# Will this change to a Trainium2 kernel pass its check?

The kernel runs 3 model parts in a row (dino, conformer, roberta) on the 8 cores of one Trainium2 chip. It is written with Tile and Bass and kept as a source tree under src/, which a build step joins into one file. The check builds it, runs it in the instruction-level simulator with the race detector on, and compares the outputs with a reference. The source before the change passes.

## The change

~~~diff
--- a/src/roberta/attention.py
+++ b/src/roberta/attention.py
@@ -3,6 +3,7 @@
 from src.common.matmul import Sums, accumulate, side_by_side
 from src.common.names import ACTF, BF16, F32, P
 from src.common.softmax import highest
+from src.common.sync import unordered
 from src.common.turn import copy, repeat, scale_shift
 from src.roberta.config import COLS, DH, DL, H, KD, KO, T, VP, col, half
 from src.roberta.traffic import send
@@ -13,7 +14,7 @@
         self.kT = k.at("acts").tile([P, 4, T], BF16, name="kT")
         self.v = k.v_tiles[layer % 2]
         self.ps, self.mT, self.pT, self.mix, self.mixT = {}, {}, {}, {}, {}
-        self.sums = [Sums(k.nc, COLS) for _ in range(2)]
+        self.sums, self.v_evacuated = [Sums(k.nc, COLS) for _ in range(2)], []
     def index(self, X, on_act):
         if self.layer:
             return X
@@ -31,7 +32,10 @@
         ps, X = self.ps["v", X], self.index(X, on_act)
         v = self.v[:, X : X + 1] if self.layer else self.v[:, bass.ds(X, 1)]
         dst = v[:, :, :, 0:DH].rearrange("p o h e -> p (o h) e")
-        copy(self.k.nc, dst, ps[:].rearrange("p (h e) -> p h e", h=H), on_act)
+        evacuated = copy(self.k.nc, dst, ps[:].rearrange("p (h e) -> p h e", h=H), on_act)
+        for other in self.v_evacuated:
+            unordered(self.k.tc, evacuated, other, "the other half")
+        self.v_evacuated.append(evacuated)
         self.k.release(ps)
     def chunk(self, name, kk, c):
         return self.k.qkv(self.layer, name, kk, slice(P * c, P * (c + 1)))
--- a/src/roberta/layer.py
+++ b/src/roberta/layer.py
@@ -38,7 +38,6 @@
     steps("dnB30 dnB31 dnB32 dnB33 fuB3 fcB0 faB2 faB3 fgB@a")
     finish_b(k, steps.norm(1, 1))
 def layers(k, send_input, beside, stores):
-    k.nc.vector.memset(k.scratch[:], 0.0)
     k.send_input, steps = send_input, None
     for layer in range(NL):
         steps = LayerSteps(k, layer, steps)
@@ -62,13 +61,13 @@
 def prefetch(k, after):
     k.params = Params(k)
     k.params.load(k.nc.gpsimd)
+    k.scratch = k.at("vectors").tile([P, 1], F32, name="scratch")
     selector(k)
     k.burst_to("w_v", 0, 0, depth=2, after=after)
 def begin(k, x_in, there, landings):
     k.enter("begin")
     k.x_in = x_in
     k.stream.hold(there)
-    k.scratch = k.at("vectors").tile([P, 1], F32, name="scratch")
     k.x_T, k.y_T = (k.at("xT").tile([P, KD, T], BF16, name=n) for n in ("x_T", "y_T"))
     k.v_tiles = [k.at("v").tile([P, 2, H, VP], BF16, name=f"v{i}") for i in range(2)]
     k.negm_tiles = [k.at("negm").tile([P, P], BF16, name=f"negm{i}") for i in range(4)]
--- a/src/roberta/params.py
+++ b/src/roberta/params.py
@@ -1,4 +1,5 @@
 from src.common.columns import BroadcastRows, Columns
+from src.common.elementwise import add
 from src.common.names import ALU, BF16, P
 from src.common.turn import copy
 from src.roberta.config import D, DL, KD, KF, NL, feat
@@ -42,6 +43,8 @@
             self.raw.broadcast(t[:], p, 3)
         self._add_raw_rows()
         self.raw.broadcast(self.in_shift[:], 0, 3)
+        self.k.nc.gpsimd.memset(self.k.scratch[:], 0.0)
+        add(self.k.nc, self.k.scratch[:], self.k.scratch[:], self.k.scratch[:], self.k.nc.gpsimd)
     def broadcast_rows(self, site, layer):
         for i, (what, p) in enumerate((("g", (64, 96)[site]), ("s", (0, 32)[site]))):
             at = (4 * layer + 2 * site + i) * 2 * D
--- a/src/roberta/steps.py
+++ b/src/roberta/steps.py
@@ -74,11 +74,11 @@
 FIRST = """
     TA0 cA0@a TA1 cA1 kA0 TA2 cA2@a TA3 cA3 kA1 kA2 kA3 KeA0@a KeA1 qA0 qA1 TB0 cB0@a TB1 cB1 qA2 TB2 cB2@a TB3 cB3 qA3
     QeA0@a QeA1 rt0
-    kB0 kB1 kB2 kB3 KeB0@a KeB1 rt1 rsA qB0 qB1 qB2 qB3 QeB1@a QeB0@a SA1 MA1 SA0 VA0 VB0 VA1 VB1 VB2 mTA1 MA0 mTA0 mcA0 SB0 MB0
-    STA0 PA0 mcA1@a VB3 VA2 VA3 VeA@a STA1 PA1 SB1 VeB PVA0 DA0 mTB0 mcB0 PVA1 xTA0 xcA0@a STB0 PB0 RA1 DA1
-    xTA1 xcA1 RA0 OA10 OA11 uA1@a OA0 OA1 uA0@a MB1 mTB1 mcB1 PVB0 STB1 PB1 DB0 xTB0 xcB0@a rsB aA1 z2 PVB1 DB1
-    RB1 z1 w14 ry z1 xTB1 xcB1@a OB10 OB11 uB1@a RB0 OB0 OB1 uB0@a gelu aA0 gA nA0 tA0 nA1 tA1 eA4@a tA2 eA0 eA6
-    eA1 eA7 eA2 eA3 upA eA5@a yA0 yA1 yA2 geA4 geA5 geA6 geA0 geA1 geA7 yA3 geA12 geA8 geA9 geA2 geA3 geA13
+    kB0 kB1 kB2 kB3 KeB0@a KeB1 rt1 rsA rsB qB0 qB1 qB2 qB3 QeB1@a QeB0@a VA0 SA1 MA1 SA0 VB0 VA1 VB1 VB2 mTA1 MA0 mTA0 mcA0
+    SB0 MB0 STA0 PA0 mcA1@a VB3 VA2 VA3 VeA@a STA1 PA1 SB1 VeB PVA0 DA0 mTB0 mcB0 PVA1 RA1 xTA0 xcA0@a STB0 PB0 DA1 RA0
+    xTA1 xcA1 OA10 OA11 uA1@a OA0 OA1 uA0@a MB1 mTB1 mcB1 PVB0 STB1 PB1 DB0 xTB0 xcB0@a z2 PVB1 DB1 aA1
+    RB1 z1 w14 xTB1 xcB1@a OB10 OB11 uB1@a RB0 OB0 OB1 uB0@a gelu aA0 gA@p nA0 tA0 nA1 tA1 eA4@a tA2 eA0 eA6
+    eA1 eA7 eA2 eA3 upA ry eA5@a yA0 yA1 yA2 geA4 geA5 geA6 geA0 geA1 geA7 yA3 geA12 geA8 geA9 geA2 geA3 geA13
     geA10 geA14 geA15 geA11
 """
 ATTENTION = """
~~~

## Review

The diff moves the scratch tile and its memset, loosens the order of the two V evacuations, and reorders the FIRST list in src/roberta/steps.py with a new gA@p suffix. Which methods do steps such as ry, rsB, rt0 and gA run, and what do the suffixes @a and @p change?

~~~text
$ cat -n src/roberta/steps.py | sed -n '1,75p'
1	from src.common.names import ACTF
2	from src.common.steps import Steps
3	from src.roberta.attention import Attention
4	from src.roberta.ffn import Ffn
5	from src.roberta.norm import Norm
6	from src.roberta.start import input_T, input_T_read, output_rows, rows_times_gain, start_residual
7	TABLES = {"exp": ACTF.Exp, "gelu": ACTF.Gelu_apprx_tanh, "sqrt": ACTF.Sqrt}
8	class LayerSteps(Steps):
9	    def __init__(self, k, layer, prev):
10	        self.k, self.layer, self.prev = k, layer, prev
11	        self.att, self.ffn = Attention(k, layer), Ffn(k, layer)
12	        self.norms = {}
13	    def norm(self, site, X):
14	        if (site, X) not in self.norms:
15	            self.norms[site, X] = Norm(self.k, site, self.layer, X)
16	        return self.norms[site, X]
17	    def ffn_side(self):
18	        return self if self.ffn.started or self.prev is None else self.prev
19	    def step(self, kind, X, n, engine):
20	        k, att, ffn, on_act = self.k, self.att, self.ffn, engine == "a"
21	        if kind in TABLES:
22	            return k.nc.scalar.preload_act_table(TABLES[kind])
23	        if kind in ("a", "g", "n", "t", "e", "r", "fa", "fz", "fc", "fg", "fn", "ft", "fe", "fr"):
24	            site = int(kind[0] == "f")
25	            owner = self.ffn_side() if site else self
26	            return self.norm_step(owner.norm(site, X), kind[-1], n, on_act, engine)
27	        return {
28	            "w": lambda: k.burst(n, after=k.last_pe),
29	            "z": lambda: k.warm_bank(n),
30	            "T": lambda: input_T(k, X, n),
31	            "c": lambda: input_T_read(k, X, n, on_act),
32	            "k": lambda: att.qk_piece("w_k", X, n),
33	            "q": lambda: att.qk_piece("w_q", X, n),
34	            "rt": lambda: rows_times_gain(k, n),
35	            "rs": lambda: start_residual(k, X),
36	            "ry": lambda: output_rows(k),
37	            "V": lambda: att.v_mm(X, (2 * n, 2 * n + 1)),
38	            "Ve": lambda: att.v_evac(X, on_act),
39	            "K": lambda: att.qk_mm("w_k", X, (n,)),
40	            "Q": lambda: att.qk_mm("w_q", X, (n,)),
41	            "Ke": lambda: att.qk_evac("w_k", X, n, on_act),
42	            "Qe": lambda: att.qk_evac("w_q", X, n, on_act),
43	            "S": lambda: att.scores(X, n),
44	            "M": lambda: att.row_max(X, n),
45	            "mT": lambda: att.max_T(X, n),
46	            "mc": lambda: att.max_T_evac(X, n, on_act),
47	            "ST": lambda: att.probs_mm(X, n),
48	            "P": lambda: att.probs_exp(X, n),
49	            "PV": lambda: att.values(X, n),
50	            "D": lambda: att.divide(X, n),
51	            "xT": lambda: att.mix_T(X, n),
52	            "xc": lambda: att.mix_T_evac(X, n, on_act),
53	            "R": lambda: att.o_residual(X, n),
54	            "O": lambda: att.o_mm(X, n // 10, n % 10),
55	            "u": lambda: att.o_send(X, n, on_act),
56	            "up": lambda: ffn.up_first(X),
57	            "y": lambda: ffn.up_second(X, n),
58	            "ge": lambda: ffn.gelu_four(X, *divmod(n, 4)),
59	            "dn": lambda: ffn.down_mm(X, n // 10, range(4 * (n % 10), 4 * (n % 10) + 4)),
60	            "DN": lambda: ffn.down_both(X, range(4 * n, 4 * n + 4)),
61	            "fu": lambda: self.ffn_side().ffn.down_send(X, n),
62	        }[kind]()
63	    def norm_step(self, norm, kind, n, on_act, engine):
64	        return {
65	            "e": lambda: norm.evacuate(n, on_act),
66	            "r": lambda: norm.residual(self.k.nc.gpsimd if engine == "p" else self.k.nc.vector),
67	            "a": lambda: norm.add(n),
68	            "z": lambda: norm.sum(n),
69	            "c": lambda: norm.count(n),
70	            "g": lambda: norm.aggregate_last() if on_act else norm.aggregate(engine == "p"),
71	            "n": lambda: norm.normalize(n),
72	            "t": lambda: norm.transpose(n),
73	        }[kind]()
74	FIRST = """
75	    TA0 cA0@a TA1 cA1 kA0 TA2 cA2@a TA3 cA3 kA1 kA2 kA3 KeA0@a KeA1 qA0 qA1 TB0 cB0@a TB1 cB1 qA2 TB2 cB2@a TB3 cB3 qA3
~~~

The step table sends V, Ve, RA, D and O to src/roberta/attention.py methods. Which tiles do the V and Ve steps allocate and release, and what does v_evac do in full?

~~~text
$ cat -n src/roberta/attention.py | sed -n '1,80p'
1	import concourse.bass as bass
2	from src.common.elementwise import add, multiply
3	from src.common.matmul import Sums, accumulate, side_by_side
4	from src.common.names import ACTF, BF16, F32, P
5	from src.common.softmax import highest
6	from src.common.turn import copy, repeat, scale_shift
7	from src.roberta.config import COLS, DH, DL, H, KD, KO, T, VP, col, half
8	from src.roberta.traffic import send
9	class Attention:
10	    def __init__(self, k, layer):
11	        self.k, self.layer = k, layer
12	        self.qT = k.at("acts").tile([P, 4, T], BF16, name="qT")
13	        self.kT = k.at("acts").tile([P, 4, T], BF16, name="kT")
14	        self.v = k.v_tiles[layer % 2]
15	        self.ps, self.mT, self.pT, self.mix, self.mixT = {}, {}, {}, {}, {}
16	        self.sums = [Sums(k.nc, COLS) for _ in range(2)]
17	    def index(self, X, on_act):
18	        if self.layer:
19	            return X
20	        own = self.k.program.index("scalar" if on_act else "vector")
21	        return own.other if X else own.side
22	    def tokens(self, X, on_act):
23	        return half(X) if self.layer else bass.ds(self.index(X, on_act) * P, P)
24	    def v_mm(self, X, kks=range(KD)):
25	        k = self.k
26	        if kks[0] == 0:
27	            self.ps["v", X] = k.bank([P, DL])
28	        x, w = lambda kk: k.x_T[:, kk, half(X)], lambda kk: k.qkv(self.layer, "w_v", kk, slice(0, DL))
29	        k.last_pe = accumulate(k.nc, self.ps["v", X][:], x, w, kks, first=kks[0] == 0, last=kks[-1] == KD - 1)
30	    def v_evac(self, X, on_act):
31	        ps, X = self.ps["v", X], self.index(X, on_act)
32	        v = self.v[:, X : X + 1] if self.layer else self.v[:, bass.ds(X, 1)]
33	        dst = v[:, :, :, 0:DH].rearrange("p o h e -> p (o h) e")
34	        copy(self.k.nc, dst, ps[:].rearrange("p (h e) -> p h e", h=H), on_act)
35	        self.k.release(ps)
36	    def chunk(self, name, kk, c):
37	        return self.k.qkv(self.layer, name, kk, slice(P * c, P * (c + 1)))
38	    def qk_mm(self, name, X, chunks=range(4)):
39	        k = self.k
40	        for c in chunks:
41	            g, i = divmod(c, 2)
42	            if i == 0:
43	                self.ps[name, X, g] = k.bank([P, 2, P])
44	            ps = self.ps[name, X, g]
45	            w, x = lambda kk: self.chunk(name, kk, c), lambda kk: k.x_T[:, kk, half(X)]
46	            k.last_pe = accumulate(k.nc, ps[:, i, :], w, x, range(KD))
47	    def qk_piece(self, name, X, q):
48	        k = self.k
49	        if q == 0:
50	            for g in range(2):
51	                self.ps[name, X, g] = k.bank([P, 2, P])
52	        slots = [self.ps[name, X, g][:, i, :] for g in range(2) for i in range(2)]
53	        for kk in (2 * q, 2 * q + 1):
54	            w, x = lambda kk, c: self.chunk(name, kk, c), lambda kk: k.x_T[:, kk, half(X)]
55	            k.last_pe = side_by_side(k.nc, slots, 2, w, x, kk, range(KD))
56	    def qk_evac(self, name, X, g, on_act):
57	        k, ps = self.k, self.ps[name, X, g]
58	        dst, bias = (self.qT, "b_q") if name == "w_q" else (self.kT, "b_k")
59	        cs, qkv, tokens = slice(2 * g, 2 * g + 2), k.params.qkv, self.tokens(X, on_act)
60	        if on_act:
61	            for i in range(2):
62	                c = 2 * g + i
63	                scale_shift(k.nc, dst[:, c, tokens], ps[:, i, :], None, qkv(bias, self.layer, s=c), on_act)
64	        else:
65	            both = repeat(qkv.cols[:, cs, qkv.at[bias] + self.layer], P)
66	            add(k.nc, dst[:, cs, tokens], ps[:], both)
67	        k.release(ps)
68	    def scores(self, X, g):
69	        k = self.k
70	        s = self.ps["s", X, g] = k.bank([P, 2, 2, T], n=2)
71	        for pair in range(2):
72	            for par in range(2):
73	                rows = slice(64 * par, 64 * (par + 1))
74	                c = 2 * g + pair
75	                k.mm(s[:, par, pair, :], self.qT[rows, c, half(X)], self.kT[rows, c, :], True, True)
76	    def row_max(self, X, g):
77	        s, m = self.ps["s", X, g], self.k.negm_tiles[2 * X + g]
78	        highest(self.k.nc, m[:, 0:4], s[:].rearrange("p a b r -> p (a b) r"), negate=True)
79	        copy(self.k.nc, m[:, 64:68], m[:, 0:4])
80	        self.k.release(s)
~~~

The diff adds a gpsimd memset and add on k.scratch inside src/roberta/params.py. Which function is that, and which tiles surround it?

~~~text
$ cat -n src/roberta/params.py | sed -n '1,80p'
1	from src.common.columns import BroadcastRows, Columns
2	from src.common.names import ALU, BF16, P
3	from src.common.turn import copy
4	from src.roberta.config import D, DL, KD, KF, NL, feat
5	from src.roberta.plan import RING
6	NORMS = ("g_a", "b_a", "g_m", "b_m")
7	INPUT = ("g_in", "b_in")
8	class Params:
9	    def __init__(self, k):
10	        self.k, self.rows = k, {}
11	        per_layer = lambda names: [(name, NL) for name in names]
12	        self.qkv = Columns(k, per_layer(("b_q", "b_k", "b_v")), "qkv", [slice(P * c, P * (c + 1)) for c in range(4)], DL)
13	        ktiles = [feat(site, kk) for site in range(2) for kk in range(KD)]
14	        self.norms = Columns(k, [*per_layer(NORMS), *((name, 1) for name in INPUT)], "norms", ktiles, D)
15	        self.up = Columns(k, [("b_up", NL * KF)], "up")
16	        for block in (self.norms, self.qkv, self.up):
17	            block.make(k.at("vectors"))
18	    def _slab(self, i, shape, name, at=0):
19	        region, first = RING[i]
20	        return self.k.arena.region(region).tile(shape, BF16, name=name, at=first + at)
21	    def load(self, eng):
22	        ins, whole = self.k.ins, lambda name, ap: [ap[:].unsqueeze(0) if name in INPUT else ap[:, :]]
23	        self.qkv.load(self._slab(1, self.qkv.rows_shape(), "qkv_rows"), eng, source=whole)
24	        self.raw = BroadcastRows(self.k, self._slab(0, [P, 4, D], "raw"))
25	        self.raw.load(0, 3, ins["b_o"][0:1, :])
26	        self.norms.load(self._slab(1, self.norms.rows_shape(), "norm_rows", 1024), eng, source=whole)
27	        for p, name in ((0, "b_a"), (32, "b_m"), (64, "g_a"), (96, "g_m")):
28	            self.raw.load(p, 0, ins[name][:, :])
29	        for p, name in zip((64, 96), INPUT):
30	            self.raw.load(p, 3, ins[name][:].unsqueeze(0))
31	        in_chunks = lambda name, ap: [ap[:, :].rearrange("l (c m) -> (l c) m", m=P)]
32	        self.up.load(self._slab(1, self.up.rows_shape(), "up_rows", 3072), eng, source=in_chunks)
33	    def _add_raw_rows(self):
34	        self.raw.load(0, 3, self.k.ins["b_in"][:].unsqueeze(0), ALU.add)
35	        self.raw.load(0, 0, self.k.ins["b_down"][:, :], ALU.add)
36	        self.raw.load(32, 0, self.k.ins["b_o"][1:NL, :], ALU.add)
37	    def broadcast_input_rows(self):
38	        self.in_gain, self.in_bias, self.in_shift = (
39	            self.k.at("in_rows").tile([P, D], BF16, name=f"in_{name}") for name in ("gain", "bias", "shift")
40	        )
41	        for t, p in ((self.in_gain, 64), (self.in_bias, 96)):
42	            self.raw.broadcast(t[:], p, 3)
43	        self._add_raw_rows()
44	        self.raw.broadcast(self.in_shift[:], 0, 3)
45	    def broadcast_rows(self, site, layer):
46	        for i, (what, p) in enumerate((("g", (64, 96)[site]), ("s", (0, 32)[site]))):
47	            at = (4 * layer + 2 * site + i) * 2 * D
48	            t = self.k.at("rows").tile([P, D], BF16, name=f"row_{what}{site}{layer}", at=at)
49	            self.raw.broadcast(t[:], p, layer)
50	            self.rows.setdefault((site, layer), []).append(t)
51	    def turn(self, bank):
52	        at, blocks = 0, (self.norms, self.qkv, self.up)
53	        for block in blocks:
54	            block.turn(bank[:, at:])
55	            at += len(block.slices) * block.pitch
56	        def store():
57	            for block in blocks:
58	                copy(self.k.nc, block.cols[:], block.turned, on_act=True)
59	        return store
60	    def of_input(self, kk):
61	        return [self.norms(name, s=KD + kk) for name in INPUT]
62	    def gain(self, site, layer, kk):
63	        return self.norms(NORMS[2 * site], layer, s=KD * site + kk)
64	    def shift(self, site, layer, kk):
65	        return self.norms(NORMS[2 * site + 1], layer, s=KD * site + kk)
~~~

The diff imports unordered from src/common/sync.py. What does it do with the later and earlier instructions?

~~~text
$ cat -n src/common/sync.py | sed -n '1,60p'
1	from concourse import mybir
2	SYNC = mybir.DependencyInfo(mybir.DependencyClass.Sync, mybir.DependencyReason.DATA)
3	def follow(tc, later, earlier, reason):
4	    tc.add_manual_dep(later.ins, earlier.ins.name, SYNC, reason=reason)
5	def unordered(tc, later, earlier, reason):
6	    tc.declare_no_dep(later.ins, earlier.ins, reason=reason)
7	def apart(tc, inst, group, reason):
8	    tc.declare_no_dep(inst.ins, group=group, reason=reason)
9	    tc.add_to_no_dep_group(group, inst.ins)
10	class Count:
11	    def __init__(self, program, name):
12	        self.sem, self.n = program.semaphore(name), 0
13	    def mark(self, inst):
14	        inst.then_inc(self.sem, 1)
15	        self.n += 1
16	        return self.n
17	class Waits:
18	    def __init__(self, engine):
19	        self.engine, self.seen = engine, {}
20	    def reach(self, count, n):
21	        if n > self.seen.get(count, 0):
22	            self.engine.wait_ge(count.sem, n)
23	            self.seen[count] = n
24	class SideJobs:
25	    def __init__(self, program, pe, dve):
26	        self.pe, self.dve, self.n, self.open = pe, dve, 0, False
27	        self.filled, self.stored = Count(program, "side_filled"), Count(program, "side_stored")
28	    def do(self, matmuls, store, own_bank=False):
29	        for _ in self.in_pieces((matmuls,), store, own_bank):
30	            pass
31	    def in_pieces(self, pieces, store, own_bank=False):
32	        if not own_bank:
33	            self.pe.reach(self.stored, self.n)
34	        pieces, self.open = [*pieces], True
35	        for piece in pieces[:-1]:
36	            piece()
37	            yield
38	        self.open = False
39	        self.filled.mark(pieces[-1]())
40	        self.n += 1
41	        self.dve.reach(self.filled, self.n)
42	        self.stored.mark(store())
43	        yield
44	class Pipeline:
45	    def __init__(self, program, banks, readers=None):
46	        self.program, self.banks = program, banks
47	        self.readers = [Waits(engine) for engine in readers or [program.nc.scalar]]
48	        self.filled = Count(program, "filled")
49	        self.emptied = [Count(program, f"emptied{i}") for i in range(len(self.readers))]
50	        self.done = {}
51	    def when_filled(self, n, *tiles):
52	        self.done.setdefault((self.filled.sem, n), []).extend(tiles)
53	    def when_emptied(self, n, *tiles, reader=0):
54	        self.done.setdefault((self.emptied[reader].sem, n), []).extend(tiles)
55	    def run(self, jobs, fill, empty, reader=lambda job: 0, name=None):
56	        pe, freed = Waits(self.program.nc.tensor), []
57	        with self.program.tc.tile_critical(name=name, done=self.done):
58	            for n, job in enumerate(jobs):
59	                if n >= self.banks:
60	                    pe.reach(*freed[n - self.banks])
~~~

The step table imports input_T, output_rows, rows_times_gain and start_residual from src/roberta/start.py. Which tiles do they read, write, allocate and release?

~~~text
$ cat -n src/roberta/start.py | sed -n '1,80p'
1	import concourse.bass as bass
2	from src.common.elementwise import add, multiply
3	from src.common.names import BF16, P
4	from src.common.turn import repeat, scale_shift
5	from src.roberta.config import D, DH, VP, feat, half
6	def selector(k):
7	    k.sel = k.at("sel").tile([P, 4, P], BF16, name="sel")
8	    for par in range(2):
9	        rows = slice(64 * par, 64 * (par + 1))
10	        k.nc.vector.tensor_copy(k.sel[rows, :, :], repeat(k.const.ident[rows, 64 * par : 64 * par + 4], P))
11	def start(k):
12	    nc = k.nc
13	    k.burst(22)
14	    for t in k.v_tiles:
15	        nc.gpsimd.memset(t[:, :, :, DH:VP], 1.0)
16	    for t in k.negm_tiles:
17	        nc.gpsimd.memset(t[:], 0.0)
18	    k.warm_bank(5)
19	def input_T(k, X, q):
20	    ps = k.x_ps[X, q] = k.bank([P, 2, P], BF16)
21	    for j in range(2):
22	        k.transpose(ps[:, j, :], k.x_in[:, X, feat(1, 2 * q + j)], k.const.ident[:])
23	def input_T_read(k, X, q, on_act):
24	    for j in range(2):
25	        gain, shift = k.params.of_input(2 * q + j)
26	        scale_shift(k.nc, k.x_T[:, 2 * q + j, half(X)], k.x_ps[X, q][:, j, :], gain, shift, on_act)
27	    k.release(k.x_ps[X, q])
28	def rows_times_gain(k, i):
29	    if i == 0:
30	        k.scaled_rows = k.at("out_rows").tile([P, 2, D], BF16, name="scaled_rows")
31	    multiply(k.nc, k.scaled_rows[:, i, :], k.x_in[:, i, :], k.params.in_gain[:])
32	def start_residual(k, X):
33	    res, index = k.at("res").tile([P, D], BF16, name="res", tag="res"), k.program.index("vector")
34	    rows = k.scaled_rows[:, bass.ds(index.other if X else index.side, 1), :].rearrange("p o d -> p (o d)")
35	    add(k.nc, res[:], rows, k.params.in_shift[:])
36	    k.res[0, X] = res
37	def output_rows(k):
38	    k.out_rows = k.at("out_rows").tile([P, D], BF16, name="out_rows")
39	    add(k.nc, k.out_rows[:], k.scaled_rows[:, 0, :], k.params.in_bias[:])
40	    k.send_input(k.out_rows[:])
~~~

Scratch hazard: Params.broadcast_input_rows now writes k.scratch, which prefetch allocates. Which places in src/ define prefetch, begin, at, enter and release, and which call prefetch and begin?

~~~text
$ grep -rnE 'def (at|enter|release|copy|add|aggregate|qkv|burst|burst_to|warm_bank|prefetch|begin|layers|tile)\(|\.(prefetch|begin|layers)\(|prefetch\(|begin\(' src
src/main.py:41:        conformer_stages.prefetch(conformer, after=dino.last_hidden)
src/main.py:50:                conformer, ahead=lambda after: roberta_stages.prefetch(roberta, after),
src/main.py:53:        roberta_stages.begin(roberta, conformer.x_next, conformer.x_there, conformer.y.landings)
src/main.py:55:            roberta_stages.layers(
src/dino/layer.py:44:def release(k):
src/dino/project.py:74:def prefetch(k):
src/dino/project.py:127:            "lp": lambda: prefetch(k),
src/common/turn.py:8:def copy(nc, out, src, on_act=False):
src/common/arena.py:26:    def tile(self, shape, dtype, name, bufs=None, tag=None, at=None):
src/common/arena.py:63:    def enter(self, stage):
src/common/arena.py:86:    def release(self, t):
src/common/stream.py:46:    def tile(self, key):
src/common/stream.py:74:    def burst(self, n, depth, after=None):
src/common/stream.py:90:    def burst_to(self, key, **how):
src/common/elementwise.py:4:def add(nc, out, a, b, engine=None):
src/common/matmul.py:32:    def begin(self, i, bank):
src/common/matmul.py:35:    def add(self, i, lhs, rhs, ks=(0,), last=False):
src/common/program.py:40:    def at(self, region):
src/common/program.py:42:    def enter(self, stage):
src/common/program.py:57:    def burst_to(self, *key, **how):
src/roberta/norm.py:13:    def add(self, ch):
src/roberta/norm.py:23:    def aggregate(self, on_pool=False):
src/roberta/layer.py:40:def layers(k, send_input, beside, stores):
src/roberta/layer.py:62:def prefetch(k, after):
src/roberta/layer.py:67:def begin(k, x_in, there, landings):
src/roberta/plan.py:52:    def warm_bank(self, n):
src/roberta/plan.py:56:    def burst(self, quarters, **how):
src/roberta/plan.py:58:    def qkv(self, layer, name, kk, cols):
src/roberta/attention.py:140:        sums.begin(ch, self.ps["o", X, ch])
src/roberta/ffn.py:13:    def _begin(self):
src/roberta/ffn.py:19:        self._begin()
src/roberta/ffn.py:65:            self.sums[X].begin(ch, self.ps[X, ch])
src/conformer/norm.py:30:    def begin(self, i):
src/conformer/norm.py:31:        super().begin(i, self.bank_of(i))
src/conformer/layer.py:15:def prefetch(c, after):
src/conformer/layer.py:21:    dst, use = mlp.up_begin(banks)
src/conformer/layer.py:108:def release(c, rows):
src/conformer/mlp.py:23:    def up_begin(self, banks):
src/conformer/mlp.py:85:        self.own.begin(i, self.c.psum1(f"{self.name}_own{i}"))
src/conformer/project.py:51:        sums.begin(0, c.psum1(f"vacc{lo}"))
(44 lines in all)
~~~

Hazards: scratch's bytes, V reads losing a wait, PSUM bank and res slot waits. Where does src/roberta/plan.py place vectors, res, out_rows, in_rows and banks, for which stages, with how many buffers?

~~~text
$ cat -n src/roberta/plan.py | sed -n '1,80p'
1	from src.common.arena import Banks, bank_rows, rows
2	from src.common.exchange import Block
3	from src.common.names import P
4	from src.common.program import Layer
5	from src.common.stream import Load, k_tiles
6	from src.roberta.config import D, DL, F, KD, LAST_PART, NL, TEXTS
7	SLAB = 8192
8	STAGES = ("roberta.begin", "roberta.first", "roberta.rest")
9	REGIONS = rows(
10	    "roberta",
11	    ("slabs0", 175936, 4 * SLAB, "conformer.mlp2", "rest"),
12	    ("slabs1", 114784, 6 * SLAB, "conformer.mlp2", "rest"),
13	    ("slabs2", 28256, 4 * SLAB, "begin", "rest"),
14	    ("vectors", 2560, 1280, "conformer.mlp2", "rest"),
15	    ("xT", 3840, 8192, "begin", "rest"),
16	    ("res", 12032, 6144, "begin", "rest", 3),
17	    ("small", 18176, 4416, "begin", "rest", 2),
18	    ("prob", 22592, 4096, "begin", "rest", 2),
19	    ("sel", 26688, 1024, "conformer.mlp2", "rest"),
20	    ("negm", 173184, 1024, "begin", "rest"),
21	    ("in_rows", 71264, 3 * 2048, "conformer.mlp2", "begin"),
22	    ("out_rows", 77408, 3 * 2048, "begin", "begin"),
23	    ("rows", 61024, 12 * 2048, "first", "rest"),
24	    ("acts", 85600, 12288, "begin", "rest"),
25	    ("recv", 97888, 8192, "begin", "rest"),
26	    ("zn", 106080, 4096, "begin", "rest", 2),
27	    ("z", 110176, 4096, "begin", "rest", 2),
28	    ("v", 163936, 4224, "begin", "rest"),
29	    ("u", 208704, 4096, "begin", "rest"),
30	)
31	BANKS = bank_rows("roberta", ("any", 0, 8, "begin", "rest"))
32	ARRIVALS = [(site, half, ch) for site in range(2) for half in range(2) for ch in range(2)] + [(1, 1, 3)]
33	DONES = [(half, ch) for half in range(2) for ch in range(2)] + [(1, 3)]
34	ROWS = [(0, 0), (1, 4), (1, 5)]
35	ROW_SEMS = [("rows", X, ch, text) for X, ch in ROWS for text in (range(TEXTS) if ch == LAST_PART else (None,))]
36	BLOCK = Block(*ARRIVALS, *DONES, *ROW_SEMS, "rows_sent", "out")
37	RING = [(f"roberta.slabs{j}", i * SLAB) for j, n in enumerate((4, 6, 4)) for i in range(n)]
38	USES = {"w_k": 64, "w_q": 64, "w_v": 16, "w_o": 16, "w_up": 64, "w_down": 16}
39	class Roberta(Layer):
40	    def __init__(self, *args):
41	        super().__init__(*args, landings=len(ROWS))
42	        self.u, self.res, self.fin, self.x_ps = {}, {}, {}, {}
43	        self.banks = Banks(self.at("any"))
44	        self.bank, self.release = self.banks.take, self.banks.release
45	        self.last_pe = None
46	    def mm(self, out, lhsT, rhs, start, stop, **kwargs):
47	        self.last_pe = self.nc.tensor.matmul(out, lhsT=lhsT, rhs=rhs, start=start, stop=stop, **kwargs)
48	        return self.last_pe
49	    def transpose(self, out, in_, identity):
50	        self.last_pe = self.nc.tensor.transpose(out, in_, identity)
51	        return self.last_pe
52	    def warm_bank(self, n):
53	        ps = self.bank([P, 512])
54	        self.last_pe = self.warm(ps[:], n)
55	        self.release(ps)
56	    def burst(self, quarters, **how):
57	        self.stream.go(self.stream.amount(quarters), **how)
58	    def qkv(self, layer, name, kk, cols):
59	        return self.weight(name, layer, 0, piece=kk // 2)[:, kk, cols]
60	    def o(self, layer, kk, cols):
61	        return self.weight("w_o", layer, 0, piece=kk)[:, kk, cols]
62	    def up(self, layer, kk, c):
63	        return self.weight("w_up", layer, kk // 2, piece=kk % 2)[:, kk % 2, P * c : P * (c + 1)]
64	    def down(self, layer, kk, cols):
65	        return self.weight("w_down", layer, kk // 4, piece=kk % 4)[:, kk % 4, cols]
66	def pieces_of(k, layer, name, s):
67	    src = k.ins[name][layer, :, :]
68	    if name in ("w_o", "w_up", "w_down"):
69	        n = {"w_o": 4, "w_up": 2, "w_down": 4}[name]
70	        return k_tiles(src, 1, n * s, n)
71	    view = src.rearrange("(q p j) n -> q p (j n)", q=4, p=P)
72	    part = lambda t, q: t[:, 2 * q : 2 * q + 2, :].rearrange("p j n -> p (j n)")
73	    return [(lambda t, q=q: part(t, q), view[q, :, :]) for q in range(4)]
74	def loads(k):
75	    turn = 2
76	    for layer in range(NL):
77	        for name, slabs in (("w_k", 1), ("w_q", 1), ("w_v", 1), ("w_o", 1), ("w_up", 4), ("w_down", 4)):
78	            for s in range(slabs):
79	                shape = {"w_o": [P, 4, D], "w_up": [P, 2, F], "w_down": [P, 4, D]}.get(name, [P, KD, DL])
80	                place, pieces = RING[turn % len(RING)], pieces_of(k, layer, name, s)
~~~

Lines 43 and 44 take and release banks through Banks of src/common/arena.py. How does take pick a bank or pair, does the class assert when none is free, and how does release order the list?

~~~text
$ cat -n src/common/arena.py | sed -n '73,110p'
73	class Banks:
74	    def __init__(self, region):
75	        self.region = region
76	        self.free = list(range(8))
77	        self.held = {}
78	    def take(self, shape, dtype=F32, n=1):
79	        starts = [b for b in self.free if n == 1 or (b % 2 == 0 and b + 1 in self.free)]
80	        first = min(starts, key=lambda b: max(self.free.index(b + i) for i in range(n)))
81	        for i in range(n):
82	            self.free.remove(first + i)
83	        t = self.region.tile(shape, dtype, name=f"b{first}", at=first * BANK)
84	        self.held[id(t)] = (t, range(first, first + n))
85	        return t
86	    def release(self, t):
87	        self.free.extend(self.held.pop(id(t))[1])
88	    def reorder(self):
89	        ((_, (held,)),) = self.held.values()
90	        self.free.sort(key=lambda b: (b // 2 != held // 2, b))
~~~

src/roberta/plan.py gives res three slots (line 16), in_rows and out_rows only early stages (21, 22), and Banks.take fails on an empty choice. What do the later attention methods, mix_T, o_residual, o_mm, o_send, divide, take and release?

~~~text
$ cat -n src/roberta/attention.py | sed -n '76,155p'
76	    def row_max(self, X, g):
77	        s, m = self.ps["s", X, g], self.k.negm_tiles[2 * X + g]
78	        highest(self.k.nc, m[:, 0:4], s[:].rearrange("p a b r -> p (a b) r"), negate=True)
79	        copy(self.k.nc, m[:, 64:68], m[:, 0:4])
80	        self.k.release(s)
81	    def max_T(self, X, g):
82	        k = self.k
83	        ps = self.ps["mT", X, g] = k.bank([P, P], BF16)
84	        k.transpose(ps[:], k.negm_tiles[2 * X + g][:], k.const.ident[:])
85	    def max_T_evac(self, X, g, on_act):
86	        k, ps = self.k, self.ps["mT", X, g]
87	        t = self.mT[X, g] = k.at("small").tile([P, P], BF16, name="mT", tag="mT")
88	        copy(k.nc, t[:], ps[:], on_act)
89	        k.release(ps)
90	    def probs_mm(self, X, g):
91	        k = self.k
92	        st = self.ps["st", X, g] = k.bank([P, 2, 2, 2, P], n=2)
93	        for pair in range(2):
94	            for par in range(2):
95	                rows = slice(64 * par, 64 * (par + 1))
96	                shift = self.mT[X, g][rows, :].unsqueeze(1).to_broadcast([64, 2, P])
97	                k.mm(st[:, par, pair, :, :], k.sel[rows, 2 * par + pair, :], shift, True, False)
98	            for kc in range(2):
99	                for par in range(2):
100	                    rows = slice(64 * par, 64 * (par + 1))
101	                    c = 2 * g + pair
102	                    k.mm(st[:, par, pair, kc, :], self.kT[rows, c, half(kc)], self.qT[rows, c, half(X)], False, kc == 1)
103	    def probs_exp(self, X, g):
104	        k, st = self.k, self.ps["st", X, g]
105	        p = self.pT[X, g] = k.at("prob").tile([P, 2, 2, 2, P], BF16, name="pT", tag="pT")
106	        flat = lambda t: t[:].rearrange("p a b c q -> p (a b c q)")
107	        k.nc.scalar.activation(flat(p), flat(st), ACTF.Exp, scale=0.125)
108	        k.release(st)
109	    def values(self, X, g):
110	        k = self.k
111	        ps = self.ps["pv", X, g] = k.bank([P, 4, VP])
112	        for i in range(4):
113	            pair, par = divmod(i, 2)
114	            p, v = lambda kc: self.pT[X, g][:, par, pair, kc, :], lambda kc: self.v[:, kc, 4 * g + i, 0 : DH + 1]
115	            k.last_pe = accumulate(k.nc, ps[:, i, 0 : DH + 1], p, v, range(2))
116	    def divide(self, X, g):
117	        k, nc = self.k, self.k.nc
118	        ps = self.ps["pv", X, g]
119	        mix = self.mix[X, g] = k.at("small").tile([P, 256], BF16, name="mix", tag="mix")
120	        rec = k.at("small").tile([P, 4], F32, name="rec", tag="rec")
121	        nc.vector.reciprocal(rec[:], ps[:, :, DH])
122	        multiply(nc, mix[:].rearrange("p (h e) -> p h e", h=4), ps[:, :, 0:DH], repeat(rec[:], DH))
123	        k.release(ps)
124	    def mix_T(self, X, g):
125	        k = self.k
126	        if X not in self.mixT:
127	            self.mixT[X] = k.at("small").tile([P, KO, P], BF16, name="mixT", tag="mixT")
128	        ps = self.ps["xT", X, g] = k.bank([P, 2, P], BF16)
129	        for j in range(2):
130	            k.transpose(ps[:, j, :], self.mix[X, g][:, P * j : P * (j + 1)], k.const.ident[:])
131	    def mix_T_evac(self, X, g, on_act):
132	        k, ps = self.k, self.ps["xT", X, g]
133	        for j in range(2):
134	            bias = k.params.qkv("b_v", self.layer, s=2 * g + j)
135	            scale_shift(k.nc, self.mixT[X][:, 2 * g + j, :], ps[:, j, :], None, bias, on_act)
136	        k.release(ps)
137	    def o_residual(self, X, ch):
138	        k, sums = self.k, self.sums[X]
139	        self.ps["o", X, ch] = k.bank([P, 512])
140	        sums.begin(ch, self.ps["o", X, ch])
141	        k.last_pe = sums.add_rows(ch, k.const.half, k.res[0, X])
142	    def o_mm(self, X, ch, g):
143	        mix, w_o = lambda kk: self.mixT[X][:, kk, :], lambda kk, cols: self.k.o(self.layer, kk, cols)
144	        self.k.last_pe = self.sums[X].add(ch, mix, w_o, range(2 * g, 2 * g + 2), last=g == 1)
145	    def o_send(self, X, ch, on_act=True):
146	        k, ps = self.k, self.ps["o", X, ch]
147	        copy(k.nc, k.u[0, X][:, col(ch)], ps[:], on_act)
148	        k.release(ps)
149	        send(k, 0, X, ch, k.u[0, X])
~~~

Those lines have values read both V halves at line 114, and o_residual take a bank at 139. V hazard: what do the docs pages say of no-dependency declarations?

~~~text
$ grep -rnE 'no_dep|no-dep|shadow|last writer|supersed|dynamic (slice|offset|index|access)|transitiv|DynSlice' docs
(library or docs, not printed)
~~~

The grep pointed to docs/trainium-docs/programming-models/02-tile.md line 327, which warns that tc.declare_no_dep from or onto a tile's write (in PSUM, also a read) may cost other accesses to those bytes their waits. Scratch hazard: in src/main.py, where do prefetch, broadcast_input_rows and begin stand?

~~~text
$ cat -n src/main.py | sed -n '22,80p'
22	        "roberta": roberta_config.input_shard_spec(),
23	    }
24	    return {f"{layer}_{name}": axes for layer, spec in specs.items() for name, axes in spec.items()}
25	def tile_stack_dino_conformer_roberta_b_kernel(tc, ins, outs):
26	    with contextlib.ExitStack() as stack:
27	        program = Program(tc, ins, outs, stack, STAGES, PLAN, BLOCKS)
28	        dino = Layer(program, "dino", outs[0])
29	        conformer = conformer_plan.Conformer(program, "conformer", outs[1])
30	        roberta = roberta_plan.Roberta(program, "roberta", outs[2])
31	        roberta.ins |= {"g_in": conformer.ins["g_out"], "b_in": conformer.ins["b_out"]}
32	        dino.feed(dino_plan.loads(dino))
33	        conformer.feed(conformer_plan.loads(conformer))
34	        roberta.feed(roberta_plan.loads(roberta))
35	        got_all = dino_stages.attention(dino)
36	        dino_stages.mlp(dino, got_all)
37	        dino.enter("down")
38	        moments = conformer_stages.first_moments(conformer)
39	        down = dino_stages.down(dino, moments.count)
40	        program.const.more()
41	        conformer_stages.prefetch(conformer, after=dino.last_hidden)
42	        with tc.manual_schedule():
43	            conformer_stages.mlp_1(
44	                conformer, dino.out_rows[0].rows[:], moments, lambda bank, row_turn: LastChunk(down, bank, row_turn),
45	                release=lambda: dino_stages.release(dino),
46	            )
47	            conformer_stages.attention(conformer)
48	            conformer_stages.convolution(conformer)
49	            conformer_stages.mlp_2(
50	                conformer, ahead=lambda after: roberta_stages.prefetch(roberta, after),
51	                spread=lambda: roberta.params.broadcast_input_rows(), columns=lambda bank: roberta.params.turn(bank),
52	            )
53	        roberta_stages.begin(roberta, conformer.x_next, conformer.x_there, conformer.y.landings)
54	        with tc.manual_schedule():
55	            roberta_stages.layers(
56	                roberta, send_input=lambda rows: conformer_stages.send_rows(conformer, rows),
57	                beside=lambda rows: conformer_stages.release(conformer, rows),
58	                stores=lambda: (dino.y.store_halves(), conformer.y.store_halves()),
59	            )
60	        roberta_stages.finish(roberta)
61	        program.exchange.close()
~~~

src/main.py lines 42 and 54 use manual_schedule, so traced order likely fixes each engine's order, and prefetch and broadcast_input_rows are the ahead and spread hooks of mlp_2. An earlier grep put the conformer's prefetch and release in src/conformer/layer.py. Where are ahead and spread called there?

~~~text
$ cat -n src/conformer/layer.py | sed -n '56,120p'
56	    assert c.free.names[0] == "b_f1down"
57	    bias = c.parts.tile([P, D], BF16, name="b_f1down", tag="x_hi")
58	    nc.gpsimd.partition_broadcast(bias[:], c.free.rows[0:1, :])
59	    scale(nc, c.at("const").tile([P, 1], F32, name="scratch")[:], c.const.minus_half[:], 1.0, nc.gpsimd)
60	    mlp.up_rest()
61	    c.ex.leaves("f1_sent", mlp.h[0][:], stop=True)
62	    more_taps(c, 28)
63	    scaled_add(nc, c.pre[:], bias[:], 0.5, x)
64	    mlp.down_others((lambda: more_taps(c, 12), lambda: more_taps(c, 10, on_act=True)), (c.diag, c.const.ident, c.half_taps))
65	    nc.scalar.preload_act_table(ACTF.Sqrt)
66	    moments = mlp.down_own(c.pre, c.x, hold=True)
67	    chunk.own(0, 0, 1)
68	    c.mean, c.rstd = finish_moments(c, moments)
69	    release()
70	def mlp_2(c, ahead, spread, columns):
71	    nc = c.nc
72	    c.enter("mlp2")
73	    c.ex.leaves("f2_sent", *(t[:] for t in c.edges), stop=True)
74	    c.ph = c.at("mlp2")
75	    mlp, dst = begin_mlp(c, "f2", c.h2, c.part2, c.x, "g_f2", "b_f2", c.ph, c.psum2("f2_up0"))
76	    scaled_add(nc, c.pre[:], c.bias_sum[:], 0.5, c.x[:])
77	    shared = share_tokens(c, "f2", mlp.h)
78	    nc.scalar.preload_act_table(ACTF.Silu)
79	    mlp.silu(0, dst)
80	    c.stream.hold(shared[0])
81	    c.issue_to("f2down", NT // 2 - 1, depth=3)
82	    ahead(shared[-1])
83	    c.warm(c.psum1("warm_t")[:], 2)
84	    mlp.up_rest()
85	    c.ex.leaves("f2_sent", mlp.h[0][:], stop=True)
86	    c.last.rows().send("rest", "f2_sent")
87	    spread()
88	    mlp.down_others()
89	    nc.scalar.preload_act_table(ACTF.Sqrt)
90	    moments = mlp.down_own(c.pre, c.x)
91	    store_columns = columns(c.psum1("columns", BF16))
92	    mean, rstd = finish_moments(c, moments)
93	    store_columns()
94	    final_rows(c, c.x, mean, rstd)
95	    mlp.sent(*c.last.rows().tiles)
96	def final_rows(c, x, mean, rstd):
97	    nc, (own, theirs) = c.nc, (c.x_next[:, i, :] for i in range(2))
98	    for sem, groups in enumerate(OUT_GROUPS):
99	        for lo, n in groups:
100	            normalize(nc, own[:, lo : lo + n], x[:, lo : lo + n], mean, rstd)
101	        cols = slice(groups[0][0], sum(groups[-1]))
102	        c.ex.to_pair(f"next{sem}", (theirs[:, cols], own[:, cols]), sent="next_sent")
103	    for sem, groups in enumerate(OUT_GROUPS):
104	        c.x_there = c.ex.arrives(f"next{sem}", theirs[:, groups[0][0] : sum(groups[-1])])
105	def send_rows(c, rows):
106	    at = lambda y, rank: y[rank * P : (rank + 1) * P, :]
107	    c.y.send("out", "rows_sent", (at, rows))
108	def release(c, rows):
109	    c.ex.leaves("next_sent", c.x_next[:], stop=True)
110	    c.ex.leaves("rows_sent", rows)
111	    c.y.landed(("out", 0, whole))
112	    before = c.last.rows()
113	    before.k.y.landed(("rest", 0, before.columns))
~~~

By printed bank order PVA0 gets no bank from VeA, and line 327 of docs/trainium-docs/programming-models/02-tile.md warns of declare_no_dep on writes. The V read therefore stays open and weighs most. Does the check report a race between VeA's write and PVA0's read?

## Verdict

1. The change moves scratch and its memset, reorders FIRST, gives gA the suffix @p and unorders the two V evacuations.
2. Scratch: vectors lives from conformer.mlp2 (plan.py:14); mlp_2 calls ahead (conformer/layer.py:82), which allocates scratch, before spread (87), which writes it. Closed.
3. res: three slots (plan.py:16), traced order rsA, rsB unchanged. Closed. Banks: replaying FIRST from an order of 0 to 7, with warm_bank first, always finds a bank or pair for the steps through PB1.
4. V: in layer 0 VeA on ACT and VeB on DVE write one tile at register offsets (attention.py:20, 32). Before, Tile likely ordered VeB after VeA, so a reader waiting for VeB was safe. Now declare_no_dep removes that order, and the page on Tile warns (line 327) that waits of other accesses can go with it.
5. PVA0 reads both halves (attention.py:114). Its other waits do not cover VeA: PA0 and mcA1 precede VeA on ACT. In the replay STA1 takes banks 6 and 7, SB1 2 and 3, PVA0 1, while VeA frees 5.
6. Whether Tile keeps VeA for the reader was not shown. Likely the register-offset write replaces it, so PVA0 races with VeA.

Forecast: data race.

## The check

~~~text
tile_stack_dino_conformer_roberta_b.py: 49 modules, 3615 lines
E   concourse.bass_interp.WorkerRaceCondition: Worker process crashed during simulation: 1 (exit code 1), 2 (exit code 1), 3 (exit code 1), 4 (exit code 1), 8 (exit code 1)
E   Worker 1 raised bass_rust.RaceCondition: Single-core race (core 0)
E   READ(v0_16852) without proper synchronization with prior op WRITE(v0_16852) which is Activation instruction #349, but this READ is only synchronized with Activation instructions through #348.
E   Prior Instruction I-17160 : ACT TensorCopy wait:S[PE_88]>=3151 out=[dt.bfloat16@v0_16852_set:R[Activation_tmp_41035][[1056, 128], [66, 8], [1, 64]]] in=[dt.float32@b5_17098_set:[[512, 128], [1, 512]]]  update:S[Activation_88]++1 layer=timed_kernel
E   Current Instruction I-17183 :  PE Matmult wait:S[DVE_88]>=427 out=[dt.float32@b1_17182_set:[[264, 128], [1, 65]]] in=[dt.bfloat16@v0_16852_set:[[1056, 128], [1, 65]], dt.bfloat16@pT_17150_set:[[1024, 128], [1, 128]]] start_tensor_calc=True stop_tensor_calc=False tile_size=(128, 128) tile_position=(0, 0) ldweights=False  layer=timed_kernel
E   Prior WRITE AP: PhysicalAccessPattern(ap=[[1056, 128], [66, 8], [1, 64]], offset=0, dtype=dt.bfloat16, dynamic_ap_info=None, memref='v0_16852', memsetref='v0_16852_set', shape_register=None, bass_ap=None)
E   Current READ AP: PhysicalAccessPattern(ap=[[1056, 128], [1, 65]], offset=0, dtype=dt.bfloat16, dynamic_ap_info=None, memref='v0_16852', memsetref='v0_16852_set', shape_register=None, bass_ap=None)
E   Shadow view of prior WRITE:3081
E   Shadow view of current READ:3091
E   Prior Instruction Traceback:
E     File "test_sim_stack_dino_conformer_roberta_b.py", line 1161, in test_tile_stack_dino_conformer_roberta_b
E       _rtest()
E     File "test_sim_stack_dino_conformer_roberta_b.py", line 867, in test_tile_stack_dino_conformer_roberta_b
E       _ret = tile_stack_dino_conformer_roberta_b_kernel(tc, ins, outs)
E     File "src/main.py:55, in tile_stack_dino_conformer_roberta_b_kernel
E       roberta_layer__layers(
E     File "src/roberta/layer.py:46, in roberta_layer__layers
E       steps(roberta_steps__FIRST)
E     File "src/common/steps.py:7, in __call__
E       self.step(kind, "AB".find(half) if half else 0, int(index or 0), engine)
E     File "src/roberta/steps.py:27, in step
E       return {
E     File "src/roberta/steps.py:38, in <lambda>
E       "Ve": lambda: att.v_evac(X, on_act),
E     File "src/roberta/attention.py:35, in v_evac
E       evacuated = common_turn__copy(self.k.nc, dst, ps[:].rearrange("p (h e) -> p h e", h=roberta_config__H), on_act)
E     File "src/common/turn.py:9, in common_turn__copy
E       return (nc.scalar.copy if on_act else nc.vector.tensor_copy)(out, src)
E   Current Instruction Traceback:
E     File "test_sim_stack_dino_conformer_roberta_b.py", line 1161, in test_tile_stack_dino_conformer_roberta_b
E       _rtest()
E     File "test_sim_stack_dino_conformer_roberta_b.py", line 867, in test_tile_stack_dino_conformer_roberta_b
E       _ret = tile_stack_dino_conformer_roberta_b_kernel(tc, ins, outs)
E     File "src/main.py:55, in tile_stack_dino_conformer_roberta_b_kernel
E       roberta_layer__layers(
E     File "src/roberta/layer.py:46, in roberta_layer__layers
E       steps(roberta_steps__FIRST)
E     File "src/common/steps.py:7, in __call__
E       self.step(kind, "AB".find(half) if half else 0, int(index or 0), engine)
E     File "src/roberta/steps.py:27, in step
...
E     File "src/common/matmul.py:4, in common_matmul__accumulate
E       mm = nc.tensor.matmul(out, lhs(k), rhs(k), start=first and k == ks[0], stop=last and k == ks[-1], **how)
E   caused by RuntimeError: in instruction I-17183: OpDebugInfo(OpDebugInfoData { op_name: None, tensorizer_id: None, filename: Some("tile_stack_dino_conformer_roberta_b.py"), lineno: Some(241), bass_funcname: Some("common_matmul__accumulate"), kernel_name: Some("test_tile_stack_dino_conformer_roberta_b:timed_kernel"), 
E   (The other workers' errors are in this exception's `raised`, and on stderr.)
1 failed
~~~

## Finding the cause

The check names PVA0's first matmul, I-17183, waiting for DVE only, while ACT copy I-17160 wrote the V half that it reads. How does accumulate in src/common/matmul.py issue its matmuls, and can the first one be given a dependency?

~~~text
$ cat -n src/common/matmul.py | sed -n '1,60p'
1	from src.common.names import P
2	def accumulate(nc, out, lhs, rhs, ks, first=True, last=True, **how):
3	    for k in ks:
4	        mm = nc.tensor.matmul(out, lhs(k), rhs(k), start=first and k == ks[0], stop=last and k == ks[-1], **how)
5	    return mm
6	def side_by_side(nc, slots, per_bank, lhs, rhs, k, ks):
7	    for j, slot in enumerate(slots):
8	        mm = nc.tensor.matmul(
9	            slot, lhs(k, j), rhs(k), start=k == ks[0] and j % per_bank == 0, stop=k == ks[-1], skip_group_check=True
10	        )
11	    return mm
12	def one_by_one(nc, slots, lhs, rhs, ks):
13	    for j, slot in enumerate(slots):
14	        mm = accumulate(nc, slot, lambda k: lhs(k, j), rhs, ks)
15	    return mm
16	def bank_slices(tiles, n, per):
17	    out = []
18	    for t in tiles:
19	        for bank in range(t.shape[1] // 512):
20	            out += [t[:, bank * 512 + i * n : bank * 512 + (i + 1) * n] for i in range(per)]
21	    return out
22	def warm(nc, const, acc, n):
23	    for _ in range(n):
24	        mm = nc.tensor.matmul(acc, const.zeros[:, 0:P], const.zeros[:], start=True, stop=True)
25	    return mm
26	class Sums:
27	    def __init__(self, nc, groups):
28	        self.nc, self.groups, self.acc, self.empty = nc, groups, {}, set()
29	    def cols(self, i):
30	        lo, n = self.groups[i]
31	        return slice(lo, lo + n)
32	    def begin(self, i, bank):
33	        self.acc[i] = bank[:, 0 : self.groups[i][1]]
34	        self.empty.add(i)
35	    def add(self, i, lhs, rhs, ks=(0,), last=False):
36	        cols, first = self.cols(i), i in self.empty
37	        self.empty.discard(i)
38	        return accumulate(self.nc, self.acc[i], lhs, lambda k: rhs(k, cols), ks, first, last)
39	    def add_rows(self, i, scale, *tiles, last=False):
40	        return self.add(i, lambda j: scale[:], lambda j, cols: tiles[j][:, cols], range(len(tiles)), last)
~~~

The lines show accumulate returns its last matmul and honours first and last, so one call per key half exposes each PV matmul. In values every such matmul gets a Sync dependency on both V evacuations. Does the check then pass, with the two evacuations still unordered?

The message names a race on v0: PE matmul I-17183 reads it (values, step PVA0) with a wait on DVE alone, synchronized with ACT through instruction 348, while ACT copy I-17160 (v_evac, step VeA, instruction 349) writes it. In layer 0 both evacuations write the tile at register offsets (attention.py, index and v_evac). Tile likely keeps VeB as the latest write of the whole tile for later readers and relied on VeB waiting for VeA. The added unordered call in v_evac removes that link, so PVA0 waits for VeB alone. In FIRST, PA0 and mcA1 stand before VeA on ACT, so the waits for pT and mT do not cover it, and no bank that VeA frees is taken before PVA0.

~~~diff
--- a/src/roberta/attention.py
+++ b/src/roberta/attention.py
@@ -3,7 +3,7 @@
 from src.common.matmul import Sums, accumulate, side_by_side
 from src.common.names import ACTF, BF16, F32, P
 from src.common.softmax import highest
-from src.common.sync import unordered
+from src.common.sync import follow, unordered
 from src.common.turn import copy, repeat, scale_shift
 from src.roberta.config import COLS, DH, DL, H, KD, KO, T, VP, col, half
 from src.roberta.traffic import send
@@ -116,7 +116,10 @@
         for i in range(4):
             pair, par = divmod(i, 2)
             p, v = lambda kc: self.pT[X, g][:, par, pair, kc, :], lambda kc: self.v[:, kc, 4 * g + i, 0 : DH + 1]
-            k.last_pe = accumulate(k.nc, ps[:, i, 0 : DH + 1], p, v, range(2))
+            for kc in range(2):
+                k.last_pe = accumulate(k.nc, ps[:, i, 0 : DH + 1], p, v, (kc,), first=kc == 0, last=kc == 1)
+                for evacuated in self.v_evacuated:
+                    follow(k.tc, k.last_pe, evacuated, "both halves of v")
     def divide(self, X, g):
         k, nc = self.k, self.k.nc
         ps = self.ps["pv", X, g]
~~~

The check likely passes. PVA0's first matmul gains a wait for ACT's copy of VeA, later PV matmuls follow it on PE, and VeB still runs without waiting for VeA. The matmuls and their start and stop flags stay the same, so the values likely stay the same too.

~~~text
tile_stack_dino_conformer_roberta_b.py: 49 modules, 3618 lines
Relative error of output 0 in the simulator: 2.994e-03
Relative error of output 1 in the simulator: 5.297e-03
Relative error of output 2 in the simulator: 7.194e-03
1 passed
~~~

The fix was run again with one part left out at a time (lines of the changed kernel):
- src/roberta/attention.py:6: needed; without it: E   NameError: name 'follow' is not defined
- src/roberta/attention.py:119: needed; without it: E   concourse.bass_interp.WorkerRaceCondition: Worker process crashed during simulation: 1 (exit code 1), 2 (exit code 1), 3 (exit code 1), 4 (exit code 1), 5 (exit code 1), 6 (exit code 1), 7 (exit c

## Why

In layer 0, VeA on ACT and VeB on DVE each write one half of tile v0 (v_evac, src/roberta/attention.py). The change declares these writes unordered; 02-tile.md (line 327) says that tc.declare_no_dep from or onto a tile's write may cost other accesses to those bytes their waits. On core 0, PVA0's first matmul, reading from the half that VeA's copy (ACT 349) wrote, was synchronized with ACT only through 348: RaceCondition. With each PV matmul dependent on both copies the check passed; without the edit at line 119 WorkerRaceCondition returned. No run removed the declaration alone or isolated the register offsets. In these runs PVA0's read of v0 raced when the copies were declared unordered and nothing was added; the kernel passed without the declaration before the change, and with it once the PV matmuls depended on both copies.

Read before the verdict: src/roberta/steps.py:1-75, src/roberta/attention.py:1-80, src/roberta/params.py:1-80, src/common/sync.py:1-60, src/roberta/start.py:1-80, src/roberta/plan.py:1-80, src/common/arena.py:73-110, src/roberta/attention.py:76-155, src/main.py:22-80, src/conformer/layer.py:56-120.
